# Will this change to a Trainium2 kernel pass its check?

The kernel runs 3 model parts in a row (fnetb, mingru, cerebras) on the 8 cores of one Trainium2 chip. It is written with Tile and Bass and kept as a source tree under src/, which a build step joins into one file. The check builds it, runs it in the instruction-level simulator with the race detector on, and compares the outputs with a reference. The source before the change passes.

## The change

~~~diff
--- a/src/common/consts.py
+++ b/src/common/consts.py
@@ -2,7 +2,7 @@
 from src.common.arena import BF, F32
 from src.common.tick import wait
 PLAN = {
-    "ident32": ("const", 0, (128, 128), F32), "ident": ("const", 512, (128, 128), BF), "ones": ("const", 1984, (1, 128), BF), "hello": ("const", 2240, (16, 16), BF),
+    "ident32": ("const", 0, (128, 128), F32), "ident": ("const", 512, (128, 128), BF), "ones": ("const", 1984, (1, 128), BF), "hello": ("act", 38528, (16, 96), BF),
 }
 def load(core):
     c = core
--- a/src/common/exchange.py
+++ b/src/common/exchange.py
@@ -23,6 +23,7 @@
         self.hidden = [tick(f"hidden_in{n}") for n in range(3)]
         self.rows, self.stats, self.slices, self.calm = (tick(n) for n in ("rows_in", "stats_in", "slices_in", "calm"))
         self.hello = tick("hello")
+        self.probes = [tick(f"probe{i}") for i in range(24)]
         self.root = [tick(f"root{i}") for i in range(3)]
         self.reads = dict.fromkeys(range(8), 0)
     def to_pair(self, arrived, read, theirs, mine):
@@ -81,4 +82,14 @@
         self.arms(send, lambda rank: c.POOL.wait_ge(self.hello.sem, 16))
         c.holds(c.dve, t)
         c.holds(c.pool, t)
+    def probe(self, i):
+        c, t = self.core, self.core.mem["hello"]
+        sems = self.probes[8 * i : 8 * i + 8]
+        send = lambda arm, rank: self.transfer(arm, 0, sems[rank], t[:, 32 + 32 * i + 4 * rank : 36 + 32 * i + 4 * rank], t[:, 0:4])
+        def landed(rank):
+            if rank == 0:
+                for r in range(1, 8):
+                    c.POOL.wait_ge(sems[r].sem, 16 if r < 4 else 8)
+        self.arms(send, landed)
+        c.holds(c.pool, t)
 
--- a/src/schedule.py
+++ b/src/schedule.py
@@ -100,6 +100,7 @@
     joined = carry.join(c, scan.ends(c))
     sided = sides.end(c, mem["xt1"], begun)
     carry.exchange(c, joined)
+    c.links.probe(0)
     c.stream.pump()
     prepared = trail.prepare(c, sided)
     c.keys.flip("aaaaaaaaaa")
@@ -162,6 +163,7 @@
     mixed = mix.cached(c, ready)
     preload(c, F.Gelu_apprx_tanh)
     mix.exchange(c, mixed)
+    c.links.probe(1)
     c.holds(c.pool, c.parts[0][0])
 def dense_part(c):
     output.exchange(c, output.project(c))
~~~

## Review

The diff adds a probe method to src/common/exchange.py that uses self.transfer, self.arms and 24 new ticks, and moves the tile hello. This look asks how transfer and arms issue their sends, which semaphores they increment and by how much, and what hello did before.

~~~text
$ cat -n src/common/exchange.py | sed -n '1,80p'
1	from concourse.libnrt import PhysicalAddress
2	from concourse.replica_groups import get_dma_mask_from_physical, logical_to_physical_core_id
3	from src.common.tick import Tick, wait
4	ARMS = 128
5	def route(arm, rank):
6	    there = PhysicalAddress.from_phys(logical_to_physical_core_id(arm.logical - arm.logical % 8 + rank))
7	    return dict(pid=there.pnc, routing_id=there.rid, dma_engine_mask=get_dma_mask_from_physical(arm.pa.phys, there.phys))
8	def engines(to):
9	    return bin(to["dma_engine_mask"]).count("1")
10	def share_out(arm, rank):
11	    to, narrow = route(arm, rank), min(route(arm, r)["dma_engine_mask"] for r in range(8))
12	    if to["dma_engine_mask"] != narrow:
13	        to["dma_engine_mask"] &= ~narrow
14	    assert engines(to) == 8, to
15	    return to
16	class Links:
17	    def __init__(self, core):
18	        tick = lambda name: Tick(core.tc, name, fresh=True)
19	        self.core = core
20	        self.sent, self.lent, self.cast, self.read = (tick(n) for n in ("sent", "lent", "cast", "read"))
21	        self.pair, self.shared = ([tick(f"{n}{e}") for e in range(4)] for n in ("pair", "shared"))
22	        self.ends, self.mix, self.x = (tick(n) for n in ("ends_in", "mix_in", "x_in"))
23	        self.hidden = [tick(f"hidden_in{n}") for n in range(3)]
24	        self.rows, self.stats, self.slices, self.calm = (tick(n) for n in ("rows_in", "stats_in", "slices_in", "calm"))
25	        self.hello = tick("hello")
26	        self.root = [tick(f"root{i}") for i in range(3)]
27	        self.reads = dict.fromkeys(range(8), 0)
28	    def to_pair(self, arrived, read, theirs, mine):
29	        c = self.core
30	        for arm in c.POOL.switch_core_id(n=ARMS):
31	            c.POOL.remote_dma(theirs, mine, arrived.sem, read.sem, **route(arm, arm.logical % 8 ^ 1))
32	        arrived.arrives(16)
33	        read.arrives(16)
34	        return c.pool.by(c.POOL.nop())
35	    def gather(self, arrived, theirs, mine, settle=True):
36	        c, G = self.core, self.core.POOL
37	        G.remote_dma_broadcast_einops(theirs, mine, arrived.sem, self.cast.sem, repeat="R p f -> S p R f")
38	        self.cast.arrives(G.remote_dma_broadcast_local_sem_inc)
39	        arrived.arrives(16)
40	        if settle:
41	            wait(G, *self.cast.now)
42	        c.pool.by(G.nop())
43	    def arms(self, send, landed=None):
44	        c, after = self.core, dict(self.reads)
45	        for arm in c.POOL.switch_core_id(n=ARMS):
46	            rank = arm.logical % 8
47	            after[rank] = self.reads[rank] + send(arm, rank)
48	            if landed:
49	                if after[rank]:
50	                    c.POOL.wait_ge(self.read.sem, after[rank])
51	                landed(rank)
52	        self.reads = after
53	        return c.pool.by(c.POOL.nop())
54	    def transfer(self, arm, rank, arrived, theirs, mine, by=route):
55	        to = by(arm, rank)
56	        self.core.POOL.remote_dma(theirs, mine, arrived.sem, self.read.sem, **to)
57	        return engines(to)
58	    def fan_out(self, arrived, theirs, mine, await_=(), calm=False):
59	        c, G, transfer = self.core, self.core.POOL, self.transfer
60	        def send(arm, rank):
61	            return sum(transfer(arm, r, arrived, theirs, mine(r), share_out) for r in range(8)) if rank == 0 else 0
62	        def landed(rank):
63	            if calm:
64	                G.nop().then_inc(self.calm.sem, 1)
65	            for tick in await_:
66	                G.wait_ge(tick.sem, 8)
67	        count = self.arms(send, landed if await_ else None)
68	        if calm:
69	            c.marks["rows"] = (self.calm, self.calm.arrives(1))
70	        return count
71	    def to_root(self, i, theirs, mine):
72	        G, arrived = self.core.POOL, self.root[i]
73	        send = lambda arm, rank: self.transfer(arm, 0, arrived, theirs(rank), mine)
74	        return self.arms(send, lambda rank: G.wait_ge(arrived.sem, 96) if rank == 0 else None)
75	    def greet(self, after):
76	        c, t = self.core, self.core.mem["hello"]
77	        v = c.dve.by(c.DVE.memset(t[:, 0:8], 0.0))
78	        wait(c.POOL, c.dve, v)
79	        wait(c.POOL, *after)
80	        send = lambda arm, rank: self.transfer(arm, rank ^ 1, self.hello, t[:, 8:16], t[:, 0:8])
~~~

Lines 54-57 count one arrival per engine in the route's mask, and line 74 waits for 96 on the root; the probe waits for 16 or 8 per sender. Hazards so far: bytes shared at act 38528, the semaphore supply for 24 ticks, the per-rank counts, and gpsimd waits that block. This look asks which lines place tiles in the act region.

~~~text
$ grep -rnE '"act"|'"'"'act'"'"'|hello|mem\[.const|38[0-9]{3}' src
src/common/arena.py:3:REGION = {"const": (0, 7168), "keys": (7168, 49152), "values": (56320, 49152), "ring": (105472, 67584), "act": (173056, 39744)}
src/common/core.py:11:        self.pe, self.act, self.dve, self.pool = (Tick(tc, n) for n in ("pe", "act", "dve", "pool"))
src/common/shared.py:3:    "xt0": ("act", 0, (128, 2, 6, 128), BF), "xt1": ("act", 3072, (128, 2, 6, 128), BF), "hidden": ("act", 6144, (128, 12, 256), BF),
src/common/shared.py:4:    "send": ("act", 12288, (128, 768), BF), "rows": ("act", 13824, (128, 768), BF), "keep": ("act", 15360, (128, 768), BF),
src/common/shared.py:5:    **{f"recv{e}": ("act", 16896 + 1536 * e, (128, 768), BF) for e in range(4)},
src/common/shared.py:6:    "stat": ("act", 39424, (128, 8), F32), "raw": ("act", 39456, (128, 12), F32), "spare": ("act", 39520, (128, 8), F32),
src/common/shared.py:7:    "square_sums": ("act", 39552, (128, 2), F32), "diag": ("act", 13824, (128, 128), BF),
src/common/consts.py:5:    "ident32": ("const", 0, (128, 128), F32), "ident": ("const", 512, (128, 128), BF), "ones": ("const", 1984, (1, 128), BF), "hello": ("const", 2240, (16, 16), BF),
src/common/exchange.py:25:        self.hello = tick("hello")
src/common/exchange.py:76:        c, t = self.core, self.core.mem["hello"]
src/common/exchange.py:80:        send = lambda arm, rank: self.transfer(arm, rank ^ 1, self.hello, t[:, 8:16], t[:, 0:8])
src/common/exchange.py:81:        self.arms(send, lambda rank: c.POOL.wait_ge(self.hello.sem, 16))
src/fnetb/plan.py:7:    "wide": ("values", LATER + 9216, (128, 768), F32), "gain_row": ("act", 23040, (1, 768), BF), "bias_row": ("act", 24576, (1, 768), BF),
src/mingru/plan.py:10:    "step_t": ("act", 35680, (12, 128), F32), "steps_t": ("act", 31584, (12, 8, 128), F32), "opened": ("act", 3072, (128, 2, 256), BF),
src/cerebras/config.py:1:EPS, SCALE = 1e-5, 0.088388348
src/cerebras/plan.py:6:    "row_in": ("act", 16896, (64, 768), BF), "rows_in": ("act", 23040, (64, 768), BF), "stat_in": ("act", 39584, (64, 8), F32),
src/cerebras/plan.py:7:    "all_mix": ("act", 26112, (128, 8, 192), BF),
src/cerebras/plan.py:8:    "all_x": ("act", 18432, (128, 8, 102), F32), "x_sent": ("act", 29600, (128, 102), F32), "h_t": ("act", 3072, (128, 12, 64), BF), "q_t": ("act", 4608, (128, 192), BF),
src/cerebras/plan.py:9:    "k_t": ("act", 4992, (128, 192), BF), "qk": ("act", 5376, (128, 192), F32), "new_v": ("act", 36608, (64, 384), BF),
src/cerebras/plan.py:10:    "spread": ("act", 37376, (64, 3, 64), BF), "scores": ("act", 0, (128, 192), F32), "weights": ("act", 768, (64, 384), F32),
src/cerebras/plan.py:11:    "fourfold": ("act", 23040, (64, 3, 4, 128), BF), "weights_t": ("act", 34656, (128, 4, 192), BF), "mix_t": ("act", 36192, (128, 192), BF),
src/cerebras/plan.py:12:    "x_own": ("act", 37760, (128, 192), F32), "end_bias": ("act", 30368, (1, 192), BF),
src/cerebras/plan.py:13:    "x_slice": ("act", 30752, (128, 192), BF), "peak": ("act", 31136, (64, 16), F32), "y_own": ("act", 31200, (128, 192), BF),
src/cerebras/plan.py:14:    "wide_rows": ("act", 31584, (128, 1536), BF), "h2_t": ("act", 0, (128, 12, 128), BF), "hidden3": ("act", 3072, (128, 6, 128), BF),
src/cerebras/plan.py:15:    **{f"all_hidden{n}": ("act", 6144 + 4096 * n, (128, 8, 256), BF) for n in range(3)},
~~~

The printed act entries leave hello, 192 bytes from 38528 to 38720, beside x_own, which ends at 37760 + 768 = 38528, and stat at 39424. Other spellings of a placement stay open. From the Tick created at src/common/core.py:11, this look asks how holds, marks and the tile memory work there.

~~~text
$ cat -n src/common/core.py | sed -n '1,75p'
1	from src.common.arena import Arena
2	from src.common.columns import Columns
3	from src.common.exchange import Links
4	from src.common.stream import Stream
5	from src.common.tick import Tick
6	class Core:
7	    def __init__(self, tc, ins, outs):
8	        self.tc, self.nc, self.ins, self.outs = tc, tc.nc, ins, outs
9	        nc = tc.nc
10	        self.PE, self.ACT, self.DVE, self.POOL, self.SP = nc.tensor, nc.scalar, nc.vector, nc.gpsimd, nc.sync
11	        self.pe, self.act, self.dve, self.pool = (Tick(tc, n) for n in ("pe", "act", "dve", "pool"))
12	        self.first, self.early, self.small, self.late = (Tick(tc, n) for n in ("first", "early", "small", "late"))
13	        self.table = [Tick(tc, f"table{i}") for i in range(7)]
14	        self.mem = Arena(nc)
15	        self.bank = self.mem.banks
16	        self.columns = Columns(self)
17	        self.stream = Stream(self)
18	        self.links = Links(self)
19	        self.listed = [self.pe, self.act, self.dve, self.pool, self.first, self.early, self.small, self.late]
20	        self.listed += self.table + self.stream.ticks
21	        self.together = [self.first, self.early, self.small, self.late, *self.table]
22	        self.free = {}
23	        self.marks = {}
24	        self.evacuated = [[] for _ in range(8)]
25	        self.kept = 0
26	        self.held = {}
27	    def section(self, name):
28	        return Section(self, name)
29	    def holds(self, tick, *tensors):
30	        assert tick.n > tick.base, tick.name
31	        self.held.update({(id(t), tick.name): (tick, tick.n, t) for t in tensors})
32	    def names(self, *names):
33	        return [self.mem[n] for n in names]
34	class Section:
35	    def __init__(self, core, name):
36	        self.core, self.name = core, name
37	    def __enter__(self):
38	        c = self.core
39	        for t in c.listed:
40	            t.base, t.seen = t.n, {}
41	        self.done, c.held = {}, {}
42	        self.ctx = c.tc.tile_critical(name=self.name, done=self.done)
43	        return self.ctx.__enter__()
44	    def __exit__(self, *error):
45	        c = self.core
46	        for tick, n, t in c.held.values():
47	            n = tick.n if tick in c.together else n
48	            self.done.setdefault((tick.sem, n - tick.base), []).append(t[:])
49	        for t in c.listed:
50	            if t.n > t.base:
51	                self.done.setdefault((t.sem, t.n - t.base), [])
52	        return self.ctx.__exit__(*error)
~~~

The act entries printed by the grep overlap none of 38528 to 38720, though the placement code itself was not shown. From src/common/arena.py:3, printed by that grep, this look asks how a PLAN entry becomes an address and whether overlap with other tiles is tracked.

~~~text
$ cat -n src/common/arena.py | sed -n '1,60p'
1	from concourse import mybir
2	BF, F32 = mybir.dt.bfloat16, mybir.dt.float32
3	REGION = {"const": (0, 7168), "keys": (7168, 49152), "values": (56320, 49152), "ring": (105472, 67584), "act": (173056, 39744)}
4	END = 212800
5	class Arena:
6	    def __init__(self, nc):
7	        self.nc, self.base = nc, -(-nc.sbuf_base // 32) * 32
8	        nc.alloc_sbuf_tensor("arena", [128, END], mybir.dt.uint8)
9	        self.banks = [nc.alloc_psum_tensor(f"bank{i}", [128, 512], F32) for i in range(8)]
10	        self.at = {}
11	    def place(self, name, region, offset, shape, dtype=BF):
12	        start, size = REGION[region]
13	        n = 2 if dtype == BF else 4
14	        for d in shape[1:]:
15	            n *= d
16	        assert offset + n <= size, (name, offset + n, size)
17	        assert offset % 32 == 0, name
18	        t = self.nc.alloc_sbuf_tensor_at(name, list(shape), dtype, offset=self.base + start + offset)
19	        self.at[name] = t
20	        return t
21	    def plan(self, table):
22	        for name, row in table.items():
23	            self.place(name, *row)
24	    def __getitem__(self, name):
25	        return self.at[name]
~~~

src/common/arena.py:11-20 places at a fixed base with alignment and size checks; 38528 is a multiple of 32 and fits. core.py:29-52 turns holds into a section's done list, relative to a base. From Tick with fresh=True at exchange.py:18, this look asks how a tick obtains and counts its semaphore.

~~~text
$ grep -rnE . src/common/tick.py
1:class Tick:
2:    def __init__(self, tc, name, fresh=False):
3:        self.sem = tc.alloc_semaphore(name, fresh=fresh)
4:        self.name, self.n, self.base, self.seen = name, 0, 0, {}
5:    def by(self, ins, k=1):
6:        ins.then_inc(self.sem, k)
7:        self.n += k
8:        return self.n
9:    def arrives(self, k):
10:        self.n += k
11:        return self.n
12:    @property
13:    def now(self):
14:        return self, self.n
15:def wait(eng, tick, value):
16:    if value > max(tick.base, tick.seen.get(id(eng), 0)):
17:        eng.wait_ge(tick.sem, value - tick.base)
18:        tick.seen[id(eng)] = value
19:def waits(eng, pairs):
20:    for tick, value in pairs:
21:        wait(eng, tick, value)
~~~

src/common/tick.py:3 passes fresh to tc.alloc_semaphore and does not bound the supply. exchange.py's new list asks for 24 more fresh ones. This look asks where lib/concourse sets the number of semaphores and what fresh and tile_critical do with them.

~~~text
$ grep -rnE 'def alloc_semaphore|fresh|def tile_critical|[Oo]ut of semaphores|NUM_SEM|num_semaphores|max_semaphores' lib/concourse
(library or docs, not printed)
~~~

The grep pointed to lib/concourse/tile_rust.pyi:734-749, where fresh ids are taken outside a poison set and a count of remaining ids is defined, and to tile_critical at line 849. This look asks what bounds the supply of fresh ids and who may clear or reuse them.

~~~text
$ cat -n lib/concourse/tile_rust.pyi | sed -n '730,756p'
(library or docs, not printed)
~~~

tile_rust.pyi:734-749 says such a semaphore is cleared at the close of the context, or sooner by free_semaphores in a critical section, and gives no figure for the supply, so that hazard stays open. For the waits of 16 for r below 4 and 8 otherwise, this look asks where the masks of exchange.py:7, and the core numbering, are defined.

~~~text
$ grep -rnE 'def get_dma_mask_from_physical|def logical_to_physical_core_id|def remote_dma\b|def remote_dma\(|_DMA_MASK|0xFF00|0x00FF|def from_phys' lib/concourse
(library or docs, not printed)
~~~

The grep pointed to lib/concourse/libnrt.py:702 for the mask function and to tile.py:1108 and bass_core_rust.pyi:242 for remote_dma. This look asks which senders to rank 0 get 16 engines and which get 8, against the probe's split at r below 4.

~~~text
$ cat -n lib/concourse/libnrt.py | sed -n '670,735p'
(library or docs, not printed)
~~~

libnrt.py:681-709 showed cores p and p^1 as siblings of one engine group (pnc//2), but puts the mask rule itself in Rust's Fabric, so which ranks get 16 stays open. This look asks for lines that state that rule in the stubs, the library or the docs.

~~~text
$ grep -rnE 'def get_dma_mask|diagonal|[Ss][Ee]-?sibling|same (SE|die|side)|0x00FF|dma_engine_mask.*(8|16)|(eight|16|8) (SDMA |DMA )?engines|(other|opposite|same) (half|die|engine group)' docs
(library or docs, not printed)
~~~

The docs lines did not state the mask rule; collectives.md:85-86 separates same-die links from cross-die ones. Open: the 16 and 8 counts, and the arrivals of rank 0's own send, which the probe never waits for. This look asks what lib/concourse says on both: the rule for masks and unwaited increments before a clear.

~~~text
$ grep -rnE 'def get_dma_mask|[Cc]ross-die|[Ss]ame[- _]die|return 0x(FF00|00FF)|0xFFFF\b|(clear|Clear).*(race|unordered|not ordered)|(race|unordered|not ordered).*clear|never waited|unwaited|nobody waits|no wait' lib/concourse
(library or docs, not printed)
~~~

Those lines settle neither point; the 96 at exchange.py:74 fits four times 16 plus four times 8. The earlier grep pointed to bass_core_rust.pyi:242. Does remote_dma's sender semaphore there also mark the landing, and are sizes limited?

~~~text
$ cat -n lib/concourse/bass_core_rust.pyi | sed -n '238,300p'
(library or docs, not printed)
~~~

The stub at bass_core_rust.pyi:242-254 gives remote_dma two semaphores but states neither their order nor a size limit, so neither half of the question was answered there. The unwaited self-arrival on core 0 remains open and weighs most. Does the check report the clear of that semaphore as unordered with its increments?

## Verdict

1. The change moves hello to act 38528, adds 24 fresh semaphores, and runs a probe from each rank to rank 0 after carry.exchange and after mix.exchange.
2. Memory: hello takes 96 x 2 = 192 bytes, 38528 to 38720. The printed act entries leave it free: x_own ends at 37760 + 768 = 38528 and stat starts at 39424. arena.py:16-17 accepts the offset. The probes write columns 32-63 and 64-95, outside greet's 0-15.
3. Counts: exchange.py:74 waits for 96 from eight senders, which fits 4 x 16 + 4 x 8. Ranks 0-3 likely share a die, so 16 below 4 and 8 above likely match; the Rust mask rule was not seen, so this stays open.
4. Blocking: by the diff each core issues its send before rank 0's waits (exchange.py:45-51), so a cycle is unlikely; the bodies in schedule.py were not read. The semaphore supply is open too.
5. Main risk: rank 0 also sends to itself on sems[0], but the loop starts at 1. exchange.py:74 and 81 wait for their arrivals. Here rank 0 waits on self.read (line 50), the sender's semaphore. core.py:49-51 covers listed ticks, and lines 19-20 do not list the Links ticks. tile_rust.pyi:735-737 has the semaphore cleared at the close of the context, or sooner by free_semaphores in a critical section. Nothing read orders those increments before that clear, so a semaphore race is likely, though whether the detector treats self.read as ordering them was not seen.

Forecast: semaphore race.

## The check

~~~text
tile_stack_fnetb_mingru_cerebras.py: 50 modules, 1679 lines
E   concourse.bass_interp.WorkerRaceCondition: Worker process crashed during simulation: 1 (exit code 1)
E   Worker 1 raised bass_rust.SemaphoreRace: Pool (I-12059) clears semaphore 145:probe0 from 16 to 0 but is not ordered after these increments of it, which may then land after it:
E     core 0 (I-3443) (incremented it to 16)
1 failed
~~~

## Finding the cause

The run answered yes: Pool I-12059 clears semaphore 145:probe0 from 16, unordered after the increments of core 0's I-3443. So rank 0's own send makes 16 increments, and no wait of the run ordered them. Where in src is probes used or waited for, and does the range line occur once?

~~~text
$ grep -rnE 'probes|range\(1, 8\)|sems\[|links\.probe' src
src/schedule.py:103:    c.links.probe(0)
src/schedule.py:166:    c.links.probe(1)
src/common/exchange.py:26:        self.probes = [tick(f"probe{i}") for i in range(24)]
src/common/exchange.py:87:        sems = self.probes[8 * i : 8 * i + 8]
src/common/exchange.py:88:        send = lambda arm, rank: self.transfer(arm, 0, sems[rank], t[:, 32 + 32 * i + 4 * rank : 36 + 32 * i + 4 * rank], t[:, 0:4])
src/common/exchange.py:91:                for r in range(1, 8):
src/common/exchange.py:92:                    c.POOL.wait_ge(sems[r].sem, 16 if r < 4 else 8)
~~~

The grep shows probes used on exchange.py:26 and 87 alone, waits on line 92, and the range line once, at 91. That loop leaves out sems[0], which the message names as probe0 with 16 increments. Does the kernel pass once rank 0 also waits for 16 on its own semaphore in both probes?

The message says that Pool I-12059 clears semaphore 145:probe0 from 16 to 0 without being ordered after the increments of I-3443 on core 0. In probe(0), src/common/exchange.py:88 makes each rank send to rank 0 on sems[rank], so rank 0 sends to itself on probe0, which gains 16. The added loop on line 91, for r in range(1, 8), leaves out r = 0, so no wait in probe meets that count. The wait of arms on self.read concerns the sender's other semaphore, and the report shows that it does not order the arrivals before the clear. probe(1) has the same gap on sems[0], which is probe8.

~~~diff
--- a/src/common/exchange.py
+++ b/src/common/exchange.py
@@ -88,7 +88,7 @@
         send = lambda arm, rank: self.transfer(arm, 0, sems[rank], t[:, 32 + 32 * i + 4 * rank : 36 + 32 * i + 4 * rank], t[:, 0:4])
         def landed(rank):
             if rank == 0:
-                for r in range(1, 8):
+                for r in range(8):
                     c.POOL.wait_ge(sems[r].sem, 16 if r < 4 else 8)
         self.arms(send, landed)
         c.holds(c.pool, t)
~~~

The kernel likely passes: rank 0 then waits for 16 on probe0 and on probe8, the count that the message gives for its own send, so both clears follow a wait. The waits on the other seven senders stay as they are, and the report named no fault in them.

~~~text
tile_stack_fnetb_mingru_cerebras.py: 50 modules, 1679 lines
Relative error of output 0 in the simulator: 3.646e-03
Relative error of output 1 in the simulator: 6.453e-03
Relative error of output 2 in the simulator: 7.481e-03
1 passed
~~~

## Why

In src/common/exchange.py, probe makes each rank send to rank 0 on sems[rank], so rank 0 also sends to itself, on probe0 in probe(0) and on probe8 in probe(1). The loop range(1, 8) waits for the other seven senders and leaves sems[0] out. The failed run raised SemaphoreRace: Pool I-12059 clears probe0 from 16 to 0 without being ordered after the increments of I-3443 on core 0. The wait in arms on self.read did not supply that order. With range(8), and nothing else altered, the kernel passed. That edit changed both probes at once and the message named only probe0, so the runs do not isolate probe8.

In these runs, the probe that left rank 0's arrivals from itself unwaited failed at the clear of their semaphore, and the probe that waited for them passed.

Read before the verdict: src/common/exchange.py:1-80, src/common/core.py:1-75, src/common/arena.py:1-60, lib/concourse/tile_rust.pyi:730-756, lib/concourse/libnrt.py:670-735, lib/concourse/bass_core_rust.pyi:238-300.
